# Will this change to a Trainium2 kernel pass its check?

The kernel runs 3 model parts in a row (wan, longf, mobilellm) on the 8 cores of one Trainium2 chip. It is written with Tile and Bass and kept as a source tree under src/, which a build step joins into one file. The check builds it, runs it in the instruction-level simulator with the race detector on, and compares the outputs with a reference. The source before the change passes.

## The change

~~~diff
--- a/src/longf/output.py
+++ b/src/longf/output.py
@@ -8,7 +8,6 @@
     with section(kit, "longf output") as s:
         pe, dve = s.pe, s.dve
         nc.scalar.preload_act_table_set(EXP_SET)
-        warm(kit, s, 4, 12)
         banks = [kit.bank(c)[:, 0:384] for c in range(2)]
         views = [s.weights(f"l_o{i}") for i in range(2)]
         ends = []
--- a/src/longf/project.py
+++ b/src/longf/project.py
@@ -1,7 +1,6 @@
 from src.common.base import ACT
 from src.common.lines import section
 from src.common.rows import pad
-from src.common.warm import warm
 from src.longf import config as C
 PARTS = ((0, 384), (384, 640))
 def pieces(x, f, lo, hi):
@@ -14,7 +13,6 @@
     with section(kit, "longf projections") as s:
         pe, dve, act = s.pe, s.dve, s.act
         w = s.weights("l_qkv")
-        warm(kit, s, 7, 3)
         pad(s, dve, sb["l_mix_all"])
         for lo, hi, u in ((0, 128, slice(C.MAIN, C.OWN)), (128, C.T, slice(0, C.MAIN))):
             out = sb["l_xt"][:, :, lo:hi].rearrange("p f (r u) -> p f r u", r=8)
@@ -44,6 +42,6 @@
             free[i] = dve.did(nc.vector.tensor_copy(sb["l_v"][:, i, :], p))
         s.keep("l_qkv")
         s.finish(dve, sb["l_v"], sb["l_xt"], kit.ps[2], kit.ps[3])
-        s.finish(pe, sb["heat"], sb["ident"], sb["l_x"], sb["l_xt"], sb["ones_sq"], sb["l_brow"])
+        s.finish(pe, sb["l_x"], sb["l_xt"], sb["ones_sq"], sb["l_brow"])
         s.finish(act, sb["l_vecs"], sb["l_bq"])
 
--- a/src/mobilellm/attend.py
+++ b/src/mobilellm/attend.py
@@ -24,7 +24,7 @@
             s.finish(dve, out, n=count)
         return count
     return Unit(
-        q=(sb["m_qb"] if h == 2 else sb["m_qa"])[part, tile], keys=[sb["m_k"][part, 0:128 * i + 128]], values=[sb["m_v"][:, b, :] for b in range(i + 1)],
+        q=(sb["m_qb"] if h == 2 else sb["m_qa"])[part, tile], keys=[sb["m_k"][part, 0:128 * i + 128]], values=[sb["m_raw"][:, b, 256:320] for b in range(i + 1)],
         out=o[part, 0:128], store=store if h else None, masks=[(i, "lower")],
     )
 def run(kit):
@@ -33,5 +33,5 @@
         with section(kit, "mobilellm attention") as s:
             pipe = Attend(kit, s, [unit(kit, s, n) for n in range(12)], False, lambda n: place(n)[2], [(6, 3)] * 2, (0, "m_keep0"))
             pipe.run()
-            pipe.finish(sb["m_qa"], sb["m_qb"], sb["m_k"], sb["m_v"], sb["lower"])
+            pipe.finish(sb["m_qa"], sb["m_qb"], sb["m_k"], sb["m_raw"], sb["lower"])
 
--- a/src/mobilellm/down.py
+++ b/src/mobilellm/down.py
@@ -2,15 +2,17 @@
 from src.common.exchange import swap_and_collect
 from src.common.lines import section
 from src.mobilellm.hidden import KEEP
-def matmuls(kit, s, name, banks):
+def matmuls(kit, s, name, banks, split=0):
     views, ends = [s.weights(f"{name}{i}") for i in range(3)], []
-    for bank, at, n, fresh in banks:
-        for k in range(12):
-            last = kit.nc.tensor.matmul(
-                kit.bank(bank)[:, 0:n], lhsT=kit.sb[f"m_hid{k // 4}"][:, k % 4, :], rhs=views[k // 4][:, k % 4, at:at + n],
-                start=fresh and k == 0, stop=k == 11, skip_group_check=True,
-            )
-        ends.append(s.pe.did(last))
+    for blocks in (range(split), range(split, 12)):
+        for bank, at, n, fresh in banks:
+            for k in blocks:
+                last = kit.nc.tensor.matmul(
+                    kit.bank(bank)[:, 0:n], lhsT=kit.sb[f"m_hid{k // 4}"][:, k % 4, :], rhs=views[k // 4][:, k % 4, at:at + n],
+                    start=fresh and k == 0, stop=k == 11, skip_group_check=True,
+                )
+            if 11 in blocks:
+                ends.append(s.pe.did(last))
     return ends
 def total(kit):
     nc, sb = kit.nc, kit.sb
@@ -35,7 +37,7 @@
     with swap_and_collect(kit, [(sb["m_part_oth"][:], sb["m_part"][:])], lambda: total(kit), every, lambda r: placed(kit, r)):
         with section(kit, "mobilellm down other") as s:
             dve, act = s.dve, s.act
-            ends = matmuls(kit, s, "m_send", ((0, 0, 384, True), (1, 384, 256, True)))
+            ends = matmuls(kit, s, "m_send", ((0, 0, 384, True), (1, 384, 256, True)), 8)
             act.after(s.pe, ends[0])
             act.did(nc.scalar.activation(sb["m_part"][:, 0:384], kit.bank(0)[:, 0:384], ACT.Copy))
             dve.after(s.pe, ends[1])
--- a/src/mobilellm/output.py
+++ b/src/mobilellm/output.py
@@ -11,7 +11,6 @@
     with swap(kit, [(sb["m_xr"][:], lambda t: sb["m_xo"][:, t:t + 4, :])]):
         with section(kit, "mobilellm output") as s:
             pe, dve, act = s.pe, s.dve, s.act
-            warm(kit, s, 0, 10)
             views = [s.weights(f"m_o{a}") for a in range(3)]
             def block(j, a):
                 for k in range(3):
@@ -22,6 +21,7 @@
                 block(j, 0)
                 block(j, 1)
                 nc.tensor.matmul(psum(kit, j), lhsT=sb["ident"][:], rhs=sb["m_yo"][:, j, :], start=False, stop=False)
+            warm(kit, s, 0, 4)
             ready = {}
             for j in OWN:
                 dve.after(pe, pe.did(block(j, 2)))
--- a/src/mobilellm/plan.py
+++ b/src/mobilellm/plan.py
@@ -10,7 +10,7 @@
     ("m_xt", [128, 6, T], BF, "m_qkv", "m_qkv"), ("m_yo", [128, BLOCKS, 128], BF, "m_qkv", "m_o"),
     ("m_ra", [128, 2, 256], BF, "m_qkv", "m_qkv"), ("m_rb", [128, 2, 256], BF, "m_qkv", "m_qkv"), ("m_rot", [128, 4, 6, 64], BF, "m_qkv", "m_qkv"),
     ("m_qa", [128, T], BF, "m_qkv", "m_attn"), ("m_qb", [64, T], BF, "m_qkv", "m_attn"), ("m_k", [128, T], BF, "m_qkv", "m_attn"),
-    ("m_v", [128, 4, 64], BF, "m_qkv", "m_attn"),
+    ("m_raw", [128, 4, 320], BF, "m_qkv", "m_attn"),
     ("m_mix_a", [128, 4, 128], BF, "m_attn", "m_o"), ("m_mix_b", [64, 4, 128], BF, "m_attn", "m_o"),
     ("m_mix_a_all", [128, 6, 128], BF, "m_attn", "m_o"), ("m_mix_b_all", [128, 3, 128], BF, "m_attn", "m_o"),
     ("m_x1", [128, BLOCKS, 128], F32, "m_o", "m_down"), ("m_xo", [128, BLOCKS, 128], BF, "m_o", "m_up"), ("m_xr", [128, 4, 128], BF, "m_o", "m_up"),
--- a/src/mobilellm/project.py
+++ b/src/mobilellm/project.py
@@ -16,16 +16,15 @@
         s.sp.after(*done)
     parts = [(sb["m_yo"][:, lo:hi, :], sb["m_xt"][:, ds(at, hi - lo), ds(pid // 2 * 128, 128)]) for lo, hi, at in ((0, 2, half * 4), (2, 5, half * -2 + 2))]
     s.load("load_j", sb["m_yo"], parts, reads=[sb["m_xt"]])
-def rotate(kit, s, i, p, free):
+def rotate(kit, s, i):
     nc, sb, dve = kit.nc, kit.sb, s.dve
     heads = lambda x: x.rearrange("p (h e) -> p h e", h=4)
-    x, a, b = heads(p[:, 0:256]), heads(sb["m_ra"][:, i % 2, :]), heads(sb["m_rb"][:, i % 2, :])
-    times = lambda out, src, table: dve.did(nc.vector.scalar_tensor_tensor(out=out, in0=src, scalar=sb["m_rstd"][:, i:i + 1], in1=table, op0=ALU.mult, op1=ALU.mult))
-    times(a, x, sb["m_cos2"][:, i, :].unsqueeze(1).to_broadcast([128, 4, 64]))
+    x, a, b = heads(sb["m_raw"][:, i, 0:256]), heads(sb["m_ra"][:, i % 2, :]), heads(sb["m_rb"][:, i % 2, :])
+    dve.did(nc.vector.tensor_tensor(out=a, in0=x, in1=sb["m_cos2"][:, i, :].unsqueeze(1).to_broadcast([128, 4, 64]), op=ALU.mult))
     for half in range(2):
         to, frm = slice(32 * half, 32 * half + 32), slice(32 - 32 * half, 64 - 32 * half)
         sin = sb["m_sin2"][:, i, to].unsqueeze(1).to_broadcast([128, 4, 32])
-        free[i] = times(b[:, :, to], x[:, :, frm], sin)
+        dve.did(nc.vector.tensor_tensor(out=b[:, :, to], in0=x[:, :, frm], in1=sin, op=ALU.mult))
     dve.after(dve)
     rot, twice = sb["m_rot"][:, i, :, :], lambda v: v[:, 3:4, :].to_broadcast([128, 2, 64])
     dve.did(nc.vector.tensor_tensor(out=rot[:, 0:3, :], in0=a[:, 0:3, :], in1=b[:, 0:3, :], op=ALU.add))
@@ -34,10 +33,10 @@
     nc, sb = kit.nc, kit.sb
     with section(kit, "mobilellm projections") as s:
         pe, dve, act = s.pe, s.dve, s.act
-        warm(kit, s, 7, 24)
+        warm(kit, s, 7, 13)
         copied = []
         for f in range(6):
-            line, dst, src = (dve, act)[f % 2], sb["m_xt"][:, f, :].rearrange("p (r u) -> p r u", r=8), sb["m_yt"][:, :, f, :]
+            line, dst, src = act if f in (2, 5) else dve, sb["m_xt"][:, f, :].rearrange("p (r u) -> p r u", r=8), sb["m_yt"][:, :, f, :]
             copied.append((line, line.did(nc.scalar.activation(dst, src, ACT.Copy) if line is act else nc.vector.tensor_copy(dst, src))))
         free, ends = {}, []
         turns = (("m_qa", 0, 128), ("m_k", 256, 128), ("m_qb", 128, 64))
@@ -50,20 +49,18 @@
         for i in range(4):
             p = kit.bank(i % 2)[:, 0:320]
             if i >= 2:
-                pe.after(dve, free[i - 2])
+                pe.after(act, free[i - 2])
             for k in range(6):
                 if i == 0:
                     pe.after(*copied[k])
                 last = nc.tensor.matmul(p, lhsT=sb["m_xt"][:, k, 128 * i:128 * i + 128], rhs=sb["m_wqkv"][:, k, :], start=k == 0, stop=k == 5)
             act.after(pe, pe.did(last))
             if i == 0:
-                there = columns(kit, s)
-                act.after(dve, there)
-                dve.after(dve, there)
+                act.after(dve, columns(kit, s))
                 residual(kit, s, copied)
-            n = act.did(nc.scalar.activation(sb["m_v"][:, i, :], p[:, 256:320], ACT.Copy, scale=sb["m_rstd"][:, i:i + 1]))
-            dve.after(act, n)
-            ends.append(rotate(kit, s, i, p, free))
+            free[i] = act.did(nc.scalar.activation(sb["m_raw"][:, i, :], p, ACT.Copy, scale=sb["m_rstd"][:, i:i + 1]))
+            dve.after(act, free[i])
+            ends.append(rotate(kit, s, i))
             if i >= 2:
                 turn(i - 2)
         turn(2)
@@ -78,7 +75,7 @@
             else:
                 dve.did(nc.vector.tensor_scalar(out=sb[name][:], in0=src, scalar1=C.SCALE, scalar2=None, op0=ALU.mult))
             s.finish(line, sb[name], kit.ps[(4 + j) // 2])
-        s.finish(dve, sb["m_rstd"], kit.ps[1], sb["m_ra"], sb["m_rb"], sb["m_rot"], sb["m_cos2"], sb["m_sin2"], sb["m_yt"], sb["m_xt"], kit.ps[0])
-        s.finish(act, sb["m_v"], kit.ps[0], sb["m_yt"], sb["m_xt"], sb["m_rstd"])
+        s.finish(dve, sb["m_rstd"], kit.ps[1], sb["m_ra"], sb["m_rb"], sb["m_rot"], sb["m_cos2"], sb["m_sin2"], sb["m_yt"], sb["m_xt"], sb["m_raw"])
+        s.finish(act, sb["m_raw"], kit.ps[0], sb["m_yt"], sb["m_xt"], sb["m_rstd"])
         s.finish(pe, sb["m_r_all"], sb["ident_f"], sb["m_xt"], sb["m_wqkv"], sb["m_rot"], sb["ident"], sb["heat"], kit.ps[3])
 
--- a/src/wan/up.py
+++ b/src/wan/up.py
@@ -39,7 +39,7 @@
             freed[m] = act.did(nc.scalar.activation(sb["hid"][rows, m, :], kit.bank(m % 8)[rows, 0:256], ACT.Gelu_apprx_tanh, bias=sb["vecs"][rows, 72 + m:73 + m]))
             if m % 4 == 3 or m == C.HT - 1:
                 for i in range(2):
-                    s.drop(f"w_up{m // 4}_{i}", hold=m == C.HT - 1)
+                    s.drop(f"w_up{m // 4}_{i}", hold=m > 11)
         s.finish(act, sb["hid"], sb["vecs"], *kit.ps)
         s.finish(pe, *(sb[f"h2{o}{c}"] for c in range(3) for o in ("", "_oth")))
 
~~~

## Review

The diff removes warm calls in longf/project.py and longf/output.py, and drops sb["heat"] and sb["ident"] from a finish call. Where do warm, heat and ident appear across src/?

~~~text
$ grep -rnE 'warm|"heat"|"ident"|m_raw|"m_v"|hold=|def finish|def drop|def keep|def section' src
src/wan/down.py:29:def keep_own(kit, half, also=()):
src/wan/down.py:40:            s.drop(name, hold=half == 0)
src/wan/down.py:43:            n = pe.did(nc.tensor.matmul(banks[c], lhsT=sb["ident"][:], rhs=sb[f"part{half}_oth"][:, c * 384:(c + 1) * 384], start=False, stop=True))
src/wan/down.py:49:        s.finish(pe, sb["hid"], sb["brow"], sb["ones_sq"], sb["ident"], sb[f"part{half}_oth"])
src/wan/norm.py:4:from src.common.warm import warm
src/wan/norm.py:34:            warm(kit, s, 2, 8)
src/wan/norm.py:47:            s.finish(s.pe, sb["heat"], kit.ps[1])
src/wan/norm.py:59:                last = nc.tensor.transpose(p[:, a * 128:(a + 1) * 128], tile(kit, 2 * b + a)[:, k * 128:(k + 1) * 128], sb["ident"][:])
src/wan/norm.py:74:        warm(kit, s, 4, 14)
src/wan/norm.py:85:        s.finish(pe, sb["x_half0"], sb["x_half1"], sb["ident"], sb["halves"], sb["mod_a_rows"], sb["heat"], kit.ps[2])
src/wan/cross.py:3:from src.common.warm import warm
src/wan/cross.py:44:            n = dve.did(dve.engine.tensor_scalar(out=sb["diag4"][:, j, :], in0=sb["ident"][:], scalar1=inverse[:, j:j + 1], scalar2=None, op0=ALU.mult))
src/wan/cross.py:85:        warm(kit, s, 2, 6)
src/wan/cross.py:95:        warm(kit, s, 7, 3)
src/wan/cross.py:99:        warm(kit, s, 7, 3)
src/wan/cross.py:104:        s.finish(s.pe, sb["memkv_all"], sb["p2"], sb["p2_t"], sb["heat"], *(sb[f"q2_t{c}"] for c in range(3)))
src/wan/cross.py:105:        s.finish(s.dve, sb["p2_t"], sb["ident"], *(sb[f"q2_t{c}"] for c in range(3)))
src/wan/output.py:27:        s.finish(pe, *(sb[f"mix_all{h}"] for h in range(3)), sb["brow"], sb["ones_sq"], sb["x1_b"], sb["ident"])
src/wan/cross_output.py:5:from src.common.warm import warm
src/wan/cross_output.py:14:            ends = wide(kit, s, "co", list(range(C.KT)), lambda k: sb[f"cmix{k // 4}"][:, k % 4, :], hold=True)
src/wan/cross_output.py:15:            warm(kit, s, 6, 8)
src/wan/cross_output.py:37:                line.after(pe, pe.did(nc.tensor.transpose(p, sb["x2_h"][:, k * 128:(k + 1) * 128], sb["ident"][:])))
src/wan/cross_output.py:47:            s.finish(pe, *(sb[f"cmix{c}"] for c in range(3)), sb["brow"], sb["ones_sq"], sb["x2_h"], sb["ident"], sb["heat"])
src/wan/mod.py:21:        s.drop(n, hold=True)
src/wan/mod.py:41:    pe.did(nc.tensor.transpose(vecs, sb["vec_rows"][:, :], sb["ident"][0:90, 0:90]))
src/wan/mod.py:46:    s.finish(pe, sb["cond_row"], sb["vec_rows"], sb["ident"], sb["ones_sq"])
src/wan/wide.py:3:def wide(kit, s, name, order, lhs, hold=False, tail=6):
src/wan/wide.py:19:            s.drop(f"w_{name}{j // 2}", hold=hold)
src/wan/wide.py:26:        s.drop(f"w_{name}{i}", hold=hold)
src/wan/wide.py:31:        last = kit.nc.tensor.transpose(psum[:, j * 128:(j + 1) * 128], src[:, k * 128:(k + 1) * 128], kit.sb["ident"][:])
src/wan/up.py:42:                    s.drop(f"w_up{m // 4}_{i}", hold=m == C.HT - 1)
src/wan/attention.py:4:from src.common.warm import warm
src/wan/attention.py:26:            warm(kit, s, 6, 4)
src/wan/memkv.py:12:        s.drop(f"w_{name}{i}", hold=True)
src/wan/memkv.py:19:            last = nc.tensor.transpose(p[:, j * 128:(j + 1) * 128], sb["mem"][:, k * 128:(k + 1) * 128], sb["ident"][:])
src/wan/qkv.py:16:        s.drop(f"w_{name}0", hold=name == "v")
src/wan/qkv.py:17:        s.drop(f"w_{name}1", hold=name == "v")
src/wan/qkv.py:66:            s.finish(s.pe, sb["ssq"], sb["ident_f"], sb["ident"])
src/wan/qkv.py:82:    return s.dve.did(kit.nc.vector.tensor_scalar(out=out, in0=kit.sb["ident"][:], scalar1=column, scalar2=None, op0=ALU.mult))
src/wan/qkv.py:109:            s.finish(s.pe, sb["rot"], sb["sum_rows"], sb["pick"], sb["ident"])
(95 lines in all)
~~~

The listing stopped at 40 of 95 lines, all in src/wan, so it did not settle whether longf or mobilellm still use warm or heat; it printed hold values such as wan/up.py:42. Which lines of src/common name warm, heat, m_raw or m_v, and where are section, drop and finish defined?

~~~text
$ grep -rnE 'warm\(|import warm|"heat"|m_raw|"m_v"|hold\b.*:|def (finish|drop|keep|section|load|weights|warm|bank|swap|after|did)|"w_up|w_up|class ' src/common
src/common/warm.py:1:def warm(kit, s, bank, count):
src/common/warm.py:3:        kit.nc.tensor.matmul(kit.bank(bank), lhsT=kit.sb["ident"][:], rhs=kit.sb["heat"][:], start=True, stop=True)
src/common/base.py:16:class Kit:
src/common/base.py:20:    def bank(self, b):
src/common/base.py:24:    def bank16(self, b):
src/common/arena.py:38:class Arena:
src/common/lines.py:2:class Line:
src/common/lines.py:5:    def did(self, inst, by=1):
src/common/lines.py:9:    def after(self, line, n=None):
src/common/lines.py:11:class Section:
src/common/lines.py:17:    def finish(self, line, *tensors, n=None):
src/common/lines.py:19:    def load(self, group, tensor, parts, engine=None, reads=()):
src/common/lines.py:27:    def weights(self, name, line=None):
src/common/lines.py:33:    def drop(self, name, line=None, n=None, hold=False):
src/common/lines.py:37:        if not hold:
src/common/lines.py:52:    def keep(self, *names):
src/common/lines.py:69:def section(kit, name):
src/common/stream.py:2:class Load:
src/common/stream.py:21:class Stream:
src/common/consts.py:6:    ("eps6", [128, 1], F32), ("eps5", [128, 1], F32), ("pick", [72, 9], F32), ("halves", [96, 24], F32), ("heat", [128, 512], BF), ("lower", [128, 128], BF), ("upper", [128, 128], BF),
src/common/consts.py:19:def load_halves(kit, s, engine):
src/common/consts.py:22:def load_pick(kit, s, engine, pid):
src/common/consts.py:28:        fills = (("heat", 0.5), ("ident", 1.0), ("ident_f", 1.0), ("lower", 0.0), ("upper", 0.0), ("ones_sq", 1.0), ("eps6", 1e-6), ("eps5", 1e-5))
src/common/consts.py:37:        for name in ("ones_sq", "heat", "eps6", "eps5"):
src/common/exchange.py:23:def swap(kit, pairs):
src/common/exchange.py:71:def swap_and_collect(kit, pairs, middle, wholes, parts):
src/common/attend.py:2:from src.common.warm import warm
src/common/attend.py:3:class Unit:
src/common/attend.py:7:class Attend:
src/common/attend.py:110:                warm(self.kit, self.s, *self.heat[n])
src/common/attend.py:121:    def finish(self, *read):
src/common/attend.py:125:        s.finish(s.pe, self.probs, kit.sb["ident"], self.turns, kit.sb["heat"], *read)
~~~

The listing shows warm issues a matmul reading ident and heat (src/common/warm.py:3) and Section.drop takes hold at lines.py:33; it found no m_raw in src/common. The diff changes hold in wan/up.py, so what do did, after, finish, drop and hold actually do in lines.py?

~~~text
$ cat -n src/common/lines.py | sed -n '1,80p'
1	from contextlib import contextmanager
2	class Line:
3	    def __init__(self, engine, sem):
4	        self.engine, self.sem, self.n = engine, sem, 0
5	    def did(self, inst, by=1):
6	        inst.then_inc(self.sem, by)
7	        self.n += by
8	        return self.n
9	    def after(self, line, n=None):
10	        self.engine.wait_ge(line.sem, line.n if n is None else n)
11	class Section:
12	    def __init__(self, kit):
13	        nc, sem = kit.nc, kit.sems
14	        self.kit, self.done, self.loaded, self.read, self.groups = kit, {}, {}, {}, {}
15	        self.pe, self.dve, self.act = Line(nc.tensor, sem["pe"]), Line(nc.vector, sem["dve"]), Line(nc.scalar, sem["act"])
16	        self.pool, self.sp = Line(nc.gpsimd, sem["pool"]), Line(nc.sync, sem["sp"])
17	    def finish(self, line, *tensors, n=None):
18	        self.done.setdefault((line.sem, line.n if n is None else n), []).extend(t[:] for t in tensors)
19	    def load(self, group, tensor, parts, engine=None, reads=()):
20	        engine = engine or self.kit.nc.sync
21	        sem = self.kit.sems[group]
22	        entry = self.groups.setdefault(group, [sem, 0, []])
23	        for dst, src in parts:
24	            engine.dma_start(out=dst, in_=src).then_inc(sem, 16)
25	            entry[1] += 16
26	        entry[2] += [tensor, *reads]
27	    def weights(self, name, line=None):
28	        stream = self.kit.stream
29	        slot = stream.slot(name)
30	        if slot in self.loaded:
31	            (line or self.pe).engine.wait_ge(stream.sems[slot], self.loaded[slot])
32	        return stream.get(name)
33	    def drop(self, name, line=None, n=None, hold=False):
34	        stream, line = self.kit.stream, line or self.pe
35	        self.read[stream.slot(name)] = (line, line.n if n is None else n)
36	        stream.release(name)
37	        if not hold:
38	            self.refill()
39	    def refill(self, line=None, n=None, upto=None):
40	        stream = self.kit.stream
41	        if line:
42	            self.sp.after(line, n)
43	        while (slot := stream.free(upto)) is not None:
44	            if slot in self.read:
45	                self.sp.after(*self.read[slot])
46	            self.loaded[slot] = stream.issue(self.loaded.get(slot, 0))
47	    def prefetch(self, count):
48	        stream = self.kit.stream
49	        for _ in range(count):
50	            slot = stream.free(None)
51	            self.loaded[slot] = stream.issue()
52	    def keep(self, *names):
53	        stream = self.kit.stream
54	        for name in names:
55	            self.read[stream.slot(name)] = (self.pe, self.pe.n)
56	    def close(self):
57	        stream = self.kit.stream
58	        for slot, (line, n) in self.read.items():
59	            if slot not in self.loaded:
60	                self.finish(line, stream.slots[slot], n=n)
61	        for line in (self.pe, self.dve, self.act, self.pool, self.sp):
62	            if line.n:
63	                self.done.setdefault((line.sem, line.n), [])
64	        for sem, n, tensors in self.groups.values():
65	            self.done.setdefault((sem, n), []).extend(t[:] for t in tensors)
66	        for slot, n in self.loaded.items():
67	            self.done.setdefault((stream.sems[slot], n), []).append(stream.slots[slot][:])
68	@contextmanager
69	def section(kit, name):
70	    s = Section(kit)
71	    with kit.tc.tile_critical(name=name, done=s.done):
72	        yield s
73	        s.close()
~~~

Section.drop refills unless hold is set (lines.py:37-38), refill issues on sync after the slot's last reader (lines.py:43-46), and close finishes read slots that were not loaded in the section (58-60). The new hold at wan/up.py:42 leaves more slots unfilled, so does stream.py require a name to be issued before weights asks for it, and what order do slots take?

~~~text
$ cat -n src/common/stream.py | sed -n '1,80p'
1	from src.common.arena import RING_SLOTS, SLOT_BYTES
2	class Load:
3	    def __init__(self, name, shape, parts, whole=False):
4	        size = 2
5	        for d in shape:
6	            size *= d
7	        assert size <= SLOT_BYTES, (name, size)
8	        self.name, self.shape, self.parts, self.whole = name, shape, parts, whole
9	PIECE = 512
10	WHOLE = 1537
11	def pieces(dst, src):
12	    n = dst.shape[-1]
13	    parts = -(-n // PIECE)
14	    if parts == 1 or n % parts or n >= WHOLE:
15	        return [(dst, src)]
16	    size = n // parts
17	    at = (slice(None),) * (len(dst.shape) - 1)
18	    return [(dst[(*at, slice(i * size, (i + 1) * size))], src[(*at, slice(i * size, (i + 1) * size))]) for i in range(parts)]
19	def block(name, src, shape, whole=False):
20	    return Load(name, shape, lambda view: [(view, src)], whole)
21	class Stream:
22	    def __init__(self, kit, loads):
23	        self.nc, self.slots, self.loads = kit.nc, kit.sb.ring, loads
24	        self.at = {load.name: i for i, load in enumerate(loads)}
25	        assert len(self.at) == len(loads)
26	        self.issued, self.released = 0, 0
27	        self.sems = [kit.tc.alloc_semaphore(f"slot{i}") for i in range(RING_SLOTS)]
28	    def view(self, i):
29	        load = self.loads[i]
30	        n = 1
31	        for d in load.shape:
32	            n *= d
33	        flat = self.slots[i % RING_SLOTS][:, 0:n]
34	        dims = " ".join(f"d{j}" for j in range(len(load.shape)))
35	        return flat.rearrange(f"p ({dims}) -> p {dims}", **{f"d{j}": d for j, d in enumerate(load.shape)})
36	    def issue(self, count=0):
37	        i = self.issued
38	        load = self.loads[i]
39	        for dst, src in (piece for pair in load.parts(self.view(i)) for piece in ([pair] if load.whole else pieces(*pair))):
40	            self.nc.sync.dma_start(out=dst, in_=src).then_inc(self.sems[i % RING_SLOTS], 16)
41	            count += 16
42	        self.issued += 1
43	        return count
44	    def slot(self, name):
45	        return self.at[name] % RING_SLOTS
46	    def free(self, upto):
47	        ready = self.issued < min(self.at[upto] if upto else len(self.loads), self.released + RING_SLOTS)
48	        return self.issued % RING_SLOTS if ready else None
49	    def release(self, name):
50	        assert self.at[name] == self.released, (name, self.loads[self.released].name)
51	        self.released += 1
52	    def get(self, name):
53	        i = self.at[name]
54	        assert self.released <= i < self.issued, (name, i, self.released, self.issued)
55	        return self.view(i)
~~~

Stream.get asserts that a name lies between released and issued (stream.py:52-55), so a held refill fails that assert where a name is asked for before its load is issued; wan/down is still to be compared. The diff rewrites rotate and drops a wait in mobilellm/project.py: what were the rstd wait and the bank reuse wait before?

~~~text
$ cat -n src/mobilellm/project.py | sed -n '1,80p'
1	from src.common.base import ACT, ALU, ds
2	from src.common.lines import section
3	from src.common.warm import warm
4	from src.mobilellm import config as C
5	def columns(kit, s):
6	    sb, p = kit.sb, kit.bank(3)[:, 0:4]
7	    row = sb["m_r_all"][:].rearrange("p r u -> p (r u)")
8	    for i in range(4):
9	        last = kit.nc.tensor.matmul(p[:, i:i + 1], lhsT=row[0:1, 128 * i:128 * i + 128], rhs=sb["ident_f"][0:1, 0:1], start=True, stop=True)
10	    s.dve.after(s.pe, s.pe.did(last))
11	    return s.dve.did(kit.nc.vector.tensor_copy(sb["m_rstd"][:], p))
12	def residual(kit, s, copied):
13	    sb, pid = kit.sb, kit.pid_sp
14	    half = pid % 2
15	    for done in copied[-2:]:
16	        s.sp.after(*done)
17	    parts = [(sb["m_yo"][:, lo:hi, :], sb["m_xt"][:, ds(at, hi - lo), ds(pid // 2 * 128, 128)]) for lo, hi, at in ((0, 2, half * 4), (2, 5, half * -2 + 2))]
18	    s.load("load_j", sb["m_yo"], parts, reads=[sb["m_xt"]])
19	def rotate(kit, s, i, p, free):
20	    nc, sb, dve = kit.nc, kit.sb, s.dve
21	    heads = lambda x: x.rearrange("p (h e) -> p h e", h=4)
22	    x, a, b = heads(p[:, 0:256]), heads(sb["m_ra"][:, i % 2, :]), heads(sb["m_rb"][:, i % 2, :])
23	    times = lambda out, src, table: dve.did(nc.vector.scalar_tensor_tensor(out=out, in0=src, scalar=sb["m_rstd"][:, i:i + 1], in1=table, op0=ALU.mult, op1=ALU.mult))
24	    times(a, x, sb["m_cos2"][:, i, :].unsqueeze(1).to_broadcast([128, 4, 64]))
25	    for half in range(2):
26	        to, frm = slice(32 * half, 32 * half + 32), slice(32 - 32 * half, 64 - 32 * half)
27	        sin = sb["m_sin2"][:, i, to].unsqueeze(1).to_broadcast([128, 4, 32])
28	        free[i] = times(b[:, :, to], x[:, :, frm], sin)
29	    dve.after(dve)
30	    rot, twice = sb["m_rot"][:, i, :, :], lambda v: v[:, 3:4, :].to_broadcast([128, 2, 64])
31	    dve.did(nc.vector.tensor_tensor(out=rot[:, 0:3, :], in0=a[:, 0:3, :], in1=b[:, 0:3, :], op=ALU.add))
32	    return dve.did(nc.vector.tensor_tensor(out=rot[:, 4:6, :], in0=twice(a), in1=twice(b), op=ALU.add))
33	def run(kit):
34	    nc, sb = kit.nc, kit.sb
35	    with section(kit, "mobilellm projections") as s:
36	        pe, dve, act = s.pe, s.dve, s.act
37	        warm(kit, s, 7, 24)
38	        copied = []
39	        for f in range(6):
40	            line, dst, src = (dve, act)[f % 2], sb["m_xt"][:, f, :].rearrange("p (r u) -> p r u", r=8), sb["m_yt"][:, :, f, :]
41	            copied.append((line, line.did(nc.scalar.activation(dst, src, ACT.Copy) if line is act else nc.vector.tensor_copy(dst, src))))
42	        free, ends = {}, []
43	        turns = (("m_qa", 0, 128), ("m_k", 256, 128), ("m_qb", 128, 64))
44	        def turn(i):
45	            pe.after(dve, ends[i])
46	            flat = sb["m_rot"][:, i, :, :].rearrange("p h e -> p (h e)")
47	            for j, (name, lo, n) in enumerate(turns):
48	                last = nc.tensor.transpose(kit.bank16(4 + j)[0:n, 128 * i:128 * i + 128], flat[:, lo:lo + n], sb["ident"][:])
49	            return last
50	        for i in range(4):
51	            p = kit.bank(i % 2)[:, 0:320]
52	            if i >= 2:
53	                pe.after(dve, free[i - 2])
54	            for k in range(6):
55	                if i == 0:
56	                    pe.after(*copied[k])
57	                last = nc.tensor.matmul(p, lhsT=sb["m_xt"][:, k, 128 * i:128 * i + 128], rhs=sb["m_wqkv"][:, k, :], start=k == 0, stop=k == 5)
58	            act.after(pe, pe.did(last))
59	            if i == 0:
60	                there = columns(kit, s)
61	                act.after(dve, there)
62	                dve.after(dve, there)
63	                residual(kit, s, copied)
64	            n = act.did(nc.scalar.activation(sb["m_v"][:, i, :], p[:, 256:320], ACT.Copy, scale=sb["m_rstd"][:, i:i + 1]))
65	            dve.after(act, n)
66	            ends.append(rotate(kit, s, i, p, free))
67	            if i >= 2:
68	                turn(i - 2)
69	        turn(2)
70	        warm(kit, s, 7, 3)
71	        n = pe.did(turn(3))
72	        for j, (name, lo, width) in enumerate(turns):
73	            line = act if j == 1 else dve
74	            line.after(pe, n)
75	            src = kit.bank16(4 + j)[0:width, 0:512]
76	            if j == 1:
77	                act.did(nc.scalar.activation(sb[name][:], src, ACT.Copy))
78	            else:
79	                dve.did(nc.vector.tensor_scalar(out=sb[name][:], in0=src, scalar1=C.SCALE, scalar2=None, op0=ALU.mult))
80	            s.finish(line, sb[name], kit.ps[(4 + j) // 2])
~~~

The diff replaces m_v [128, 4, 64] by m_raw [128, 4, 320] in mobilellm/plan.py, which is larger by 2048 bytes per partition in bf16. Where does arena.py place such tiles?

~~~text
$ cat -n src/common/arena.py | sed -n '1,75p'
1	from src.common.base import BF, F32, U8, nbytes
2	ARENA_BYTES = 206 * 1024
3	RING_SLOTS, SLOT_BYTES = 18, 6144
4	PAD = 64
5	FAR = 5
6	def round_up(n):
7	    return (n + PAD - 1) // PAD * PAD
8	def plan(rows, stages, base):
9	    for far in range(FAR, 0, -1):
10	        out = place(rows, stages, base, far)
11	        if not isinstance(out, str):
12	            return out
13	    raise AssertionError(out)
14	def place(rows, stages, base, far):
15	    at = {s: i for i, s in enumerate(stages)}
16	    size_of = lambda r: round_up(nbytes(r[1], r[2]))
17	    life = lambda r: at[r[4]] - at[r[3]] + 1
18	    todo = sorted(rows, key=lambda r: (life(r) < len(stages), -life(r) * size_of(r), r[0]))
19	    placed, out = [], {}
20	    for name, shape, dtype, first, last in todo:
21	        lo, hi, size = at[first], at[last], round_up(nbytes(shape, dtype))
22	        assert lo <= hi and name not in out, name
23	        best = None
24	        for offset in sorted({0, *(o + s for o, s, _, _ in placed), *(o - size for o, _, _, _ in placed)}):
25	            if offset < 0 or offset + size > base:
26	                continue
27	            gap = far
28	            for o, s, a, b in placed:
29	                if o < offset + size and offset < o + s:
30	                    gap = min(gap, a - hi if a > hi else lo - b)
31	            if gap > 0 and (best is None or gap > best[0]):
32	                best = (gap, offset)
33	        if not best:
34	            return f"{name}: no {size} bytes at {first}..{last}"
35	        placed.append((best[1], size, lo, hi))
36	        out[name] = (best[1], shape, dtype)
37	    return out
38	class Arena:
39	    def __init__(self, ctx, nc, rows, groups, stages):
40	        region = ctx.enter_context(nc.sbuf_tensor("arena", [128, ARENA_BYTES], U8))
41	        base = nc.lookup_mloc(region).addr
42	        self.ring = [
43	            nc.alloc_sbuf_tensor_at(f"ring{i}", [128, SLOT_BYTES // 2], BF, offset=base + i * SLOT_BYTES)
44	            for i in range(RING_SLOTS)
45	        ]
46	        at, self.of, named = RING_SLOTS * SLOT_BYTES, {}, {r[0]: r for r in rows}
47	        for group in groups:
48	            size = 0
49	            for name in group:
50	                _, shape, dtype, _, _ = named.pop(name)
51	                self.of[name] = nc.alloc_sbuf_tensor_at(name, list(shape), dtype, offset=base + at)
52	                size = max(size, round_up(nbytes(shape, dtype)))
53	            at += size
54	        for name, (offset, shape, dtype) in plan(list(named.values()), stages, ARENA_BYTES - at).items():
55	            self.of[name] = nc.alloc_sbuf_tensor_at(name, list(shape), dtype, offset=base + at + offset)
56	        self.ps = [ctx.enter_context(nc.psum_tensor(f"ps{i}", [128, 1024], F32)) for i in range(4)]
57	    def __getitem__(self, name):
58	        return self.of[name]
~~~

In arena.py:14-37 rows get offsets by declared stage lives, so m_raw cannot share bytes with another row of m_qkv..m_attn; project.py shows PE waiting on dve's free[i-2] at 53. The diff moves warm on bank 0 in mobilellm/output.py behind accumulating matmuls; does psum(kit, j) ever select bank 0?

~~~text
$ cat -n src/mobilellm/output.py | sed -n '1,60p'
1	from src.common.base import ACT
2	from src.common.exchange import swap
3	from src.common.lines import section
4	from src.common.warm import warm
5	from src.mobilellm import config as C
6	from src.mobilellm.hidden import OWN, Hidden, gain
7	def psum(kit, j):
8	    return kit.bank(3 + j)[:, 0:128]
9	def run(kit):
10	    nc, sb = kit.nc, kit.sb
11	    with swap(kit, [(sb["m_xr"][:], lambda t: sb["m_xo"][:, t:t + 4, :])]):
12	        with section(kit, "mobilellm output") as s:
13	            pe, dve, act = s.pe, s.dve, s.act
14	            warm(kit, s, 0, 10)
15	            views = [s.weights(f"m_o{a}") for a in range(3)]
16	            def block(j, a):
17	                for k in range(3):
18	                    x = sb["m_mix_b_all"][:, k, :] if a == 2 else sb["m_mix_a_all"][:, 3 * a + k, :]
19	                    last = nc.tensor.matmul(psum(kit, j), lhsT=views[a][:, k, 128 * j:128 * j + 128], rhs=x, start=a == 0 and k == 0, stop=a == 2 and k == 2)
20	                return last
21	            for j in OWN:
22	                block(j, 0)
23	                block(j, 1)
24	                nc.tensor.matmul(psum(kit, j), lhsT=sb["ident"][:], rhs=sb["m_yo"][:, j, :], start=False, stop=False)
25	            ready = {}
26	            for j in OWN:
27	                dve.after(pe, pe.did(block(j, 2)))
28	                act.after(dve, dve.did(nc.vector.tensor_copy(sb["m_xo"][:, j, :], psum(kit, j))))
29	                ready[j] = (act, act.did(nc.scalar.activation(sb["m_xg"][:, j, :], psum(kit, j), ACT.Copy, scale=gain(kit, j))))
30	            s.finish(dve, sb["m_xo"])
31	            s.finish(act, sb["m_xg"], sb["l_vecs"])
32	            for i in range(3):
33	                s.drop(f"m_o{i}", hold=True)
34	            hidden = Hidden(kit, s)
35	            hidden.batch(0, OWN, ready)
36	            for j in OWN:
37	                dve.after(*ready[j])
38	                copied = dve.did(nc.vector.tensor_copy(sb["m_x1"][:, j, :], psum(kit, j)))
39	            act.after(dve, copied)
40	            squared = act.did(nc.scalar.activation(sb["m_sq"][:], sb["m_x1"][:], ACT.Square))
41	            pe.after(dve, copied)
42	            hidden.batch(1, OWN)
43	            pe.after(act, squared)
44	            hidden.squares(OWN)
45	            hidden.seeds()
46	            s.keep(*(f"m_up{k}" for k in OWN))
47	            s.finish(dve, kit.ps[1], kit.ps[2], kit.ps[3], sb["m_x1"])
48	            s.finish(act, sb["m_sq"], sb["m_x1"])
49	            s.finish(pe, sb["m_mix_a_all"], sb["m_mix_b_all"], sb["m_yo"], sb["m_x1"], sb["m_sq"], sb["m_xg"], sb["ident"], sb["ident_f"], sb["ones_sq"], sb["heat"], *kit.ps)
~~~

psum(kit, j) is bank 3 + j (output.py:7-8) and BLOCKS of j come from OWN, so the moved warm on bank 0 meets no accumulating psum there; Hidden is constructed later at line 34. The diff also splits the matmuls over m_hid tiles in mobilellm/down.py, which imports hidden.py. Which banks does Hidden use?

~~~text
$ cat -n src/mobilellm/hidden.py | sed -n '1,75p'
1	from src.mobilellm import config as C
2	OWN, OTHER = range(C.BLOCKS), range(C.BLOCKS, C.KT)
3	KEEP = ((6, 0, 3), (7, 3, 2))
4	def gain(kit, k):
5	    return kit.sb["l_vecs"][:, 35 + k:36 + k]
6	class Hidden:
7	    def __init__(self, kit, s):
8	        self.kit, self.s, self.views = kit, s, {}
9	    def scaled(self, k):
10	        sb = self.kit.sb
11	        return sb["m_xg"][:, k, :] if k in OWN else sb["m_xrg"][:, k - C.BLOCKS, :]
12	    def squared(self, k):
13	        sb = self.kit.sb
14	        return sb["m_sq"][:, k, :] if k in OWN else sb["m_sqr"][:, k - C.BLOCKS, :]
15	    def batch(self, b, blocks, ready={}):
16	        for k in blocks:
17	            if k not in self.views:
18	                self.views[k] = self.s.weights(f"m_up{k}")
19	            if k in ready:
20	                self.s.pe.after(*ready[k])
21	            for a in range(2):
22	                for m in range(4):
23	                    at = 512 * b + 128 * m
24	                    last = self.kit.nc.tensor.matmul(
25	                        self.kit.bank(2 * b + a)[:, 128 * m:128 * m + 128], lhsT=self.views[k][:, a, at:at + 128], rhs=self.scaled(k),
26	                        start=k == 0 and m == 0, stop=k == C.KT - 1, skip_group_check=True,
27	                    )
28	        return self.s.pe.did(last)
29	    def squares(self, blocks):
30	        for k in blocks:
31	            last = self.kit.nc.tensor.matmul(self.kit.bank(4)[:, 0:128], lhsT=self.kit.sb["ones_sq"][:], rhs=self.squared(k), start=k == 0, stop=k == C.KT - 1)
32	        return self.s.pe.did(last)
33	    def seeds(self):
34	        sb = self.kit.sb
35	        for bank, first, n in KEEP:
36	            for j in range(n):
37	                out = self.kit.bank(bank)[:, 128 * j:128 * j + 128]
38	                last = self.kit.nc.tensor.matmul(out, lhsT=sb["m_x1"][:, first + j, :], rhs=sb["ident_f"][:], start=j == 0, stop=False, skip_group_check=True)
39	        return self.s.pe.did(last)
~~~

In output.py, Hidden uses banks 0-3 in batch (hidden.py:25), bank 4 in squares and banks 6 and 7 in seeds, and its k == 0, m == 0 start follows the moved warm on PE; m_hid writers were not shown. The diff now hands m_raw slices as values to Attend; how does src/common/attend.py use values and finish reads?

~~~text
$ cat -n src/common/attend.py | sed -n '66,127p'
66	        back = 1 if self.wide else 2
67	        if n >= back:
68	            for line, count in self.emptied[n - back]:
69	                pe.after(line, count)
70	        t, prob, ends = self.turned_at(n), self.prob(n), {}
71	        for b in range(u.width // 128):
72	            last = pe.engine.matmul(t[:, b * 128:(b + 1) * 128], lhsT=prob[:, b * 128:(b + 1) * 128], rhs=self.kit.sb["diag"][:, n % 3, :], start=True, stop=True)
73	            if b == 3:
74	                ends[512] = pe.did(last)
75	        ends[u.width] = self.turned[n] = ends.get(u.width) or pe.did(last)
76	        out = self.turns[:, n % 3, 0:u.width]
77	        split = [(act, 0, 512), (dve, 512, 1024)] if self.wide and n % 2 else [(act, 0, u.width)]
78	        self.emptied[n] = []
79	        for line, lo, hi in split:
80	            if n >= 3:
81	                line.after(pe, self.mixed[n - 3])
82	            line.after(pe, ends[hi])
83	            copy = line.engine.activation(out[:, lo:hi], t[:, lo:hi], ACT.Copy) if line is act else line.engine.tensor_copy(out[:, lo:hi], t[:, lo:hi])
84	            self.emptied[n].append((line, line.did(copy)))
85	    def mix(self, n):
86	        pe, u = self.s.pe, self.units[n]
87	        bank = self.out_bank(n)
88	        if bank in self.freed:
89	            pe.after(self.s.dve, self.freed[bank])
90	        for line, count in self.emptied[n]:
91	            pe.after(line, count)
92	        blocks = len(u.values)
93	        for b, v in enumerate(u.values):
94	            rhs = self.turns[:, n % 3, b * 128:(b + 1) * 128]
95	            last = pe.engine.matmul(u.out, lhsT=v, rhs=rhs, start=b == 0, stop=b == blocks - 1)
96	        self.mixed[n] = pe.did(last)
97	        if u.store:
98	            self.s.dve.after(pe, self.mixed[n])
99	            self.freed[bank] = u.store(self.s.dve)
100	    def run(self):
101	        last = len(self.units) - 1
102	        self.s.act.engine.preload_act_table_set(EXP_SET)
103	        for n in range(last + 4):
104	            for m in ([n] if self.wide else [0, 1] if n == 0 else [n + 1]):
105	                if m <= last:
106	                    self.scores(m)
107	            if n == self.refill[0]:
108	                self.s.refill(self.s.pe, self.scored[n], self.refill[1])
109	            if n < len(self.heat):
110	                warm(self.kit, self.s, *self.heat[n])
111	            if 0 <= n - 1 <= last:
112	                self.exp(n - 1)
113	            if 0 <= n - 2 <= last:
114	                self.diagonal(n - 2)
115	            if n <= last:
116	                self.top(n)
117	            if 0 <= n - 2 <= last:
118	                self.turn(n - 2)
119	            if 0 <= n - 3 <= last:
120	                self.mix(n - 3)
121	    def finish(self, *read):
122	        kit, s = self.kit, self.s
123	        s.finish(s.dve, kit.sb["att_stat"], kit.sb["diag"], *kit.ps, kit.sb["ident"], self.turns)
124	        s.finish(s.act, self.probs, self.turns, *kit.ps)
125	        s.finish(s.pe, self.probs, kit.sb["ident"], self.turns, kit.sb["heat"], *read)
~~~

attend.py:93-95 answers that each value is only a PE lhsT, and finish(*read) registers the names under PE (line 125), so m_raw is covered there. Next from the wan/up.py hunk: which weight loads do up and down issue, with which hold, refill or HT, so that Stream.get at stream.py:54 can be counted?

~~~text
$ grep -rnE '(block|Load)\(f?"|w_(up|down)|w_dn|HT\b.*=|^KT|KT, |refill\(|prefetch\(|\.keep\(|drop\(|weights\(|HT\)|wide\(kit|keep_own\(' src/wan
src/wan/down.py:9:        for m in range(C.HT):
src/wan/down.py:18:            views = [s.weights(f"w_down{half}_{i}") for i in range(5)]
src/wan/down.py:28:            s.keep(*(f"w_down{half}_{i}" for i in range(5)))
src/wan/down.py:29:def keep_own(kit, half, also=()):
src/wan/down.py:34:        views = [s.weights(f"w_down{half}_{i}") for i in range(5)]
src/wan/down.py:39:        for name in (*(f"w_down{half}_{i}" for i in range(5)), *also):
src/wan/down.py:40:            s.drop(name, hold=half == 0)
src/wan/norm.py:78:        s.refill(dve, ready, "w_o5")
src/wan/query.py:9:    ends = wide(kit, s, "cq", list(range(C.KT)), lambda k: sb[f"x1_t{k // 4}"][:, k % 4, :])
src/wan/config.py:2:KT, HEADS, G, TILES = 12, 3, 384, 4
src/wan/config.py:5:HT = 18
src/wan/config.py:10:    "wan_w_mod": (GROUPED, None), "wan_cond": (None, GROUPED), "wan_mem": ("hbm", None), "wan_w_up": (None, "hbm"), "wan_b_up": ("hbm",), "wan_w_down": ("hbm", None),
src/wan/output.py:11:        ends = wide(kit, s, "o", ORDER, lambda k: block(kit, k), True, 4)
src/wan/output.py:12:        s.refill(pe, ends[0])
src/wan/cross_output.py:14:            ends = wide(kit, s, "co", list(range(C.KT)), lambda k: sb[f"cmix{k // 4}"][:, k % 4, :], hold=True)
src/wan/plan.py:2:from src.wan.config import D, G, H, HALF, HEADS, HT, KT, TILES
src/wan/plan.py:3:STAGES = ["w_mod", "w_ln", "w_qkv", "w_attn", "w_mix", "w_o", "w_cq", "w_cross", "w_co", "w_up", "w_down", "w_out"]
src/wan/plan.py:6:    ("vec_rows", [90, 128], BF, "w_mod", "w_mod"), ("vecs", [128, 90], F32, "w_mod", "w_up"),
src/wan/plan.py:11:    ("mem", [128, D], BF, "w_mod", "w_qkv"), ("mem_t", [128, KT, 128], BF, "w_qkv", "w_qkv"),
src/wan/plan.py:17:    *((f"x_half{j}", [128, 2, D], BF, "w_mod", "w_ln") for j in range(2)), ("ln_stat", [128, 84], F32, "w_ln", "w_ln"), *((f"h_t{b}", [128, KT, 256], BF, "w_ln", "w_qkv") for b in range(2)),
src/wan/plan.py:36:    ("x2_h", [128, D], BF, "w_co", "w_co"), *((f"h2{o}{c}", [128, 4, 128], BF, "w_co", "w_up") for c in range(3) for o in ("", "_oth")),
src/wan/plan.py:37:    ("hid", [128, HT, 256], BF, "w_up", "l_o"), ("x2g", [128, HALF], F32, "w_down", "l_o"),
src/wan/plan.py:38:    *((f"part{i}{o}", [128, HALF], BF, "w_down", "l_o") for i in range(2) for o in ("", "_oth")),
src/wan/plan.py:39:    *((f"y0_{h}", [128, HALF], BF, "w_down", "l_up") for h in ("lo", "hi")),
src/wan/mod.py:14:    views = [s.weights(n) for n in names]
src/wan/mod.py:21:        s.drop(n, hold=True)
src/wan/wide.py:3:def wide(kit, s, name, order, lhs, hold=False, tail=6):
src/wan/wide.py:5:    def weights(j):
src/wan/wide.py:7:            views[j // 2] = s.weights(f"w_{name}{j // 2}")
src/wan/wide.py:10:        w = weights(j)[:, j % 2, c * 512:(c + 1) * 512]
src/wan/wide.py:19:            s.drop(f"w_{name}{j // 2}", hold=hold)
src/wan/wide.py:26:        s.drop(f"w_{name}{i}", hold=hold)
src/wan/up.py:13:        def weights(m):
src/wan/up.py:16:                views[b] = [s.weights(f"w_up{b}_{i}") for i in range(2)]
src/wan/up.py:19:            w, p = weights(m), kit.bank(m % 8)[block(m), 128 * t:128 * t + 128]
src/wan/up.py:26:        for m in range(C.HT):
src/wan/up.py:36:                s.refill(pe, n)
src/wan/up.py:42:                    s.drop(f"w_up{m // 4}_{i}", hold=m == C.HT - 1)
src/wan/weights.py:9:        return [block(f"w_{name}{i}", rows(w, 6 * i, 6), (6, G)) for i in range(2)]
src/wan/weights.py:11:    first = [block(f"w_mod_a{k // 2}", rows(w_a, k, n), (n, D)) for k, n in ((0, 2), (2, 1))]
(52 lines in all)
~~~

HT is 18 (config.py:5) and down reads five w_down loads per half (wan/down.py:18, 34); half 0 drops are held (line 40). Longf follows with l_qkv and l_o named in the diff. Which longf lines ask for, drop or keep weights, refill, or use warm, heat or ident after the removals?

~~~text
$ grep -rnE 'warm|heat|"ident"|weights\(|drop\(|\.keep\(|keep_own|refill\(|block\(f?"|Load\(f?"|hold=|kit\.ps\[|s\.finish\(pe' src/longf
src/longf/down.py:5:from src.common.warm import warm
src/longf/down.py:20:                views[k // 4] = s.weights(f"l_down{k // 4}")
src/longf/down.py:24:                s.drop(f"l_down{k // 4}", hold=True)
src/longf/down.py:29:        warm(kit, s, 4, 12)
src/longf/down.py:45:        s.finish(dve, sb["m_rs"], sb["y1"], sb["l_z"], sb["l_x1"], sb["l_gm"], sb["l_bm"], sb["l_stat"], kit.ps[0], kit.ps[2])
src/longf/down.py:47:        s.finish(pe, sb["l_hid"], sb["ident"], sb["ones_sq"], sb["l_brow"], sb["y1"], sb["l_stat"], sb["ident_f"], sb["heat"], kit.ps[2])
src/longf/output.py:4:from src.common.warm import warm
src/longf/output.py:11:        warm(kit, s, 4, 12)
src/longf/output.py:13:        views = [s.weights(f"l_o{i}") for i in range(2)]
src/longf/output.py:23:        s.drop("l_o0", hold=True)
src/longf/output.py:24:        s.drop("l_o1", hold=True)
src/longf/output.py:25:        s.refill(upto="m_up6")
src/longf/output.py:26:        warm(kit, s, 4, 6)
src/longf/output.py:32:        s.finish(dve, sb["l_x1"], sb["l_z"], sb["l_res"], sb["l_ga"], sb["l_ba"], sb["l_stat"], kit.ps[0])
src/longf/output.py:33:        s.finish(pe, sb["l_mix_all"], sb["l_x1b"], sb["ident"], sb["ones_sq"], sb["l_brow"], sb["heat"], kit.ps[2])
src/longf/project.py:4:from src.common.warm import warm
src/longf/project.py:16:        w = s.weights("l_qkv")
src/longf/project.py:17:        warm(kit, s, 7, 3)
src/longf/project.py:30:                    s.refill(pe)
src/longf/project.py:33:                s.finish(act, sb[name], kit.ps[a])
src/longf/project.py:45:        s.keep("l_qkv")
src/longf/project.py:46:        s.finish(dve, sb["l_v"], sb["l_xt"], kit.ps[2], kit.ps[3])
src/longf/project.py:47:        s.finish(pe, sb["heat"], sb["ident"], sb["l_x"], sb["l_xt"], sb["ones_sq"], sb["l_brow"])
src/longf/enter.py:23:        s.pe.did(kit.nc.tensor.transpose(p, kit.sb["l_rows"][:, :], kit.sb["ident"][0:44, 0:44]))
src/longf/enter.py:28:        s.finish(s.dve, kit.sb["l_vecs"], kit.sb["l_bq"], kit.ps[3])
src/longf/enter.py:29:        s.finish(s.pe, kit.sb["l_rows"], kit.sb["ident"])
src/longf/enter.py:41:                    last = nc.tensor.transpose(p[:, (f - 3 * j) * 128:(f - 3 * j + 1) * 128], y0[:, f * 128:(f + 1) * 128], sb["ident"][:])
src/longf/enter.py:48:                s.finish(line, sb["l_xs"], kit.ps[2])
src/longf/enter.py:49:            s.finish(s.pe, y0, sb["ident"])
src/longf/up.py:13:                w = s.weights(f"l_up{m // 4}")
src/longf/up.py:22:                s.drop(f"l_up{m // 4}", hold=True)
src/longf/up.py:23:                s.refill(upto="m_up6")
src/longf/up.py:25:        s.finish(pe, sb["l_x1t0"], sb["l_x1t1"])
src/longf/weights.py:11:    out.append(Load("l_qkv", (KT, 3, 128), qkv))
src/longf/weights.py:18:    out += [Load(f"l_o{i}", (4, D), output(i)) for i in range(2)]
src/longf/weights.py:19:    out += [block(f"l_up{i}", ins["longf_w_up"][:, 512 * i:512 * i + 512].rearrange("(k p) c -> p k c", p=128), (KT, 512)) for i in range(6)]
src/longf/weights.py:20:    out += [block(f"l_down{i}", ins["longf_w_down"][512 * i:512 * i + 512, :].rearrange("(k p) c -> p k c", p=128), (4, D)) for i in range(6)]
~~~

In longf, output.py:26 keeps a warm, so heat stays read; project.py has ident and heat in its finish and its removed warm; refills stand at project.py:30, output.py:25 and up.py:23. From the plan.py hunk and hold: which rows live into m_qkv or m_attn beside m_raw, and where is keep_own called?

~~~text
$ grep -rnE '", "m_[a-z]+"\)|STAGES =|Arena\(|keep_own\(|(block|Load)\(f"w_(down|up)|w_down\{|Stream\(|\("(m_qkv|m_wqkv|heat)"|stages\b.*GROUP|GROUPS' src
src/landing.py:1:GROUPS = (
src/landing.py:6:    ("mix_all0", "h2_oth0", "part0_oth", "m_mix_b_all"), ("mix_all1", "h2_oth1", "part1_oth", "m_xr"), ("mix_all2", "h2_oth2", "m_part_oth"),
src/wan/down.py:18:            views = [s.weights(f"w_down{half}_{i}") for i in range(5)]
src/wan/down.py:28:            s.keep(*(f"w_down{half}_{i}" for i in range(5)))
src/wan/down.py:29:def keep_own(kit, half, also=()):
src/wan/down.py:34:        views = [s.weights(f"w_down{half}_{i}") for i in range(5)]
src/wan/down.py:39:        for name in (*(f"w_down{half}_{i}" for i in range(5)), *also):
src/wan/plan.py:3:STAGES = ["w_mod", "w_ln", "w_qkv", "w_attn", "w_mix", "w_o", "w_cq", "w_cross", "w_co", "w_up", "w_down", "w_out"]
src/wan/plan.py:29:    ("diag", [128, 3, 128], BF, "w_attn", "m_attn"), ("att_stat", [128, 16], F32, "w_attn", "m_attn"),
src/wan/weights.py:19:        out += [block(f"w_up{b}_{i}", rows(ins["wan_w_up"], 6 * i, 6)[:, :, c:c + n], (6, n)) for i in range(2)]
src/wan/weights.py:23:        out += [block(f"w_down{half}_{i}", rows(w, 4 * i, 4)[:, :, cols], (4, HALF), True) for i in range(4)]
src/wan/weights.py:25:        out.append(Load(f"w_down{half}_4", (2, HALF), last))
src/mobilellm/config.py:2:GROUPS, BLOCKS, WIDE, HALF = 6, 5, 640, 1536
src/mobilellm/plan.py:3:STAGES = ["m_in", "m_qkv", "m_attn", "m_o", "m_up", "m_down", "m_out"]
src/mobilellm/plan.py:5:    ("m_wqkv", [128, 6, 320], BF, "l_up", "m_qkv"),
src/mobilellm/plan.py:7:    ("m_cos2", [128, 4, 64], BF, "l_up", "m_qkv"), ("m_sin2", [128, 4, 64], BF, "l_up", "m_qkv"),
src/mobilellm/plan.py:8:    ("m_ys", [128, 6, OWN], BF, "l_down", "m_in"), ("m_yt", [128, 8, 6, OWN], BF, "l_down", "m_qkv"),
src/mobilellm/plan.py:9:    ("m_rs", [1, OWN], F32, "l_down", "m_in"), ("m_r_all", [1, 8, OWN], F32, "l_down", "m_qkv"), ("m_rstd", [128, 4], F32, "m_qkv", "m_qkv"),
src/mobilellm/plan.py:10:    ("m_xt", [128, 6, T], BF, "m_qkv", "m_qkv"), ("m_yo", [128, BLOCKS, 128], BF, "m_qkv", "m_o"),
src/mobilellm/plan.py:11:    ("m_ra", [128, 2, 256], BF, "m_qkv", "m_qkv"), ("m_rb", [128, 2, 256], BF, "m_qkv", "m_qkv"), ("m_rot", [128, 4, 6, 64], BF, "m_qkv", "m_qkv"),
src/mobilellm/plan.py:12:    ("m_qa", [128, T], BF, "m_qkv", "m_attn"), ("m_qb", [64, T], BF, "m_qkv", "m_attn"), ("m_k", [128, T], BF, "m_qkv", "m_attn"),
src/mobilellm/plan.py:13:    ("m_v", [128, 4, 64], BF, "m_qkv", "m_attn"),
src/mobilellm/plan.py:14:    ("m_mix_a", [128, 4, 128], BF, "m_attn", "m_o"), ("m_mix_b", [64, 4, 128], BF, "m_attn", "m_o"),
src/mobilellm/plan.py:15:    ("m_mix_a_all", [128, 6, 128], BF, "m_attn", "m_o"), ("m_mix_b_all", [128, 3, 128], BF, "m_attn", "m_o"),
src/mobilellm/plan.py:16:    ("m_x1", [128, BLOCKS, 128], F32, "m_o", "m_down"), ("m_xo", [128, BLOCKS, 128], BF, "m_o", "m_up"), ("m_xr", [128, 4, 128], BF, "m_o", "m_up"),
src/mobilellm/plan.py:17:    ("m_xg", [128, BLOCKS, 128], BF, "m_o", "m_up"), ("m_sq", [128, BLOCKS, 128], BF, "m_o", "m_up"),
src/mobilellm/plan.py:18:    ("m_xrg", [128, 4, 128], BF, "m_up", "m_up"), ("m_sqr", [128, 4, 128], BF, "m_up", "m_up"), ("m_norm", [128, 128], F32, "m_up", "m_up"),
src/mobilellm/plan.py:19:    ("m_gate", [128, 2, 512], F32, "m_up", "m_up"), ("m_up", [128, 2, 512], F32, "m_up", "m_up"), ("m_sg", [128, 2, 512], BF, "m_up", "m_up"),
src/mobilellm/plan.py:20:    *((f"m_hid{b}", [128, 4, 128], BF, "m_up", "m_out") for b in range(3)), ("m_part", [128, WIDE], BF, "m_down", "m_out"), ("m_part_oth", [128, WIDE], BF, "m_down", "m_out"),
src/mobilellm/plan.py:21:    ("y2_0", [128, 384], BF, "m_out", "m_out"), ("y2_1", [128, 256], BF, "m_out", "m_out"),
src/mobilellm/plan.py:22:    ("y2_all0", [128, 4, 640], BF, "m_down", "m_out"), ("y2_all1", [128, 4, 512], BF, "m_down", "m_out"),
src/mobilellm/enter.py:21:        w = s.weights("m_qkv", s.dve)
src/mobilellm/enter.py:28:        s.drop("m_qkv", s.dve, hold=True)
src/mobilellm/up.py:35:            gate, up, sg = (sb[name][:, b % 2, :] for name in ("m_gate", "m_up", "m_sg"))
src/mobilellm/weights.py:11:    out.append(Load("m_qkv", (KT, 320), qkv))
src/mobilellm/attend.py:8:    if me >= C.GROUPS:
src/mobilellm/attend.py:32:    with deliver(kit, [sb["m_mix_a_all"][:], sb["m_mix_b_all"][:]], lambda me: sends(kit, me), C.GROUPS):
src/schedule.py:17:GROUPS_OF_LOADS = ("load_a", "load_c0", "load_x0", "load_x1", "load_b", "load_c", "load_d", "load_e", "load_f", "load_g", "load_h", "load_i", "load_j")
src/schedule.py:63:    down.keep_own(kit, 0)
src/schedule.py:74:    down.keep_own(kit, 1, ("l_qkv",))
(56 lines in all)
~~~

The last grep shows keep_own at schedule.py:63 and 74, with l_qkv dropped by the second, and the m_ rows alive in m_qkv and m_attn. The joined load order and the bytes that all rows together need of the arena (206 * 1024 per partition, arena.py:2) were not printed, so both stay open in part.

## Verdict

1. Bank reuse: before, PE waited for DVE's last read of p (project.py:28, 53). Now ACT copies p to m_raw, the rewritten rotate reads m_raw, and PE waits for ACT's free[i-2]; dve.after(act) orders those reads. ACT still waits for columns, whose m_rstd DVE no longer reads.
2. Copies: f=4 on DVE and f=5 on ACT are the last on each line, so residual's waits cover all six; closed.
3. m_raw: PE reads it as lhsT (attend.py:93-95), and finish registers it (125). arena.py:29-31 refuses overlapping lives. The m_qkv rows printed look small; the full total was not computed, so out of memory stays open but unlikely.
4. Moved warm writes bank 0; psum is banks 3 upward (output.py:8), and Hidden starts bank 0 later. Closed.
5. Down split: each bank starts at k=0, and its did follows k=11. No wait stands inside; closed on those lines.
6. Wan up hold: the last four slots stay empty. Refill after m=11 allows 6+18=24 loads from w_up's first (stream.py:47); 10 w_up, 10 w_down, l_qkv and two l_o make 23, so get likely holds before project.py:30 refills. Slots that were read but not loaded in the section are finished at lines.py:58-60. The joined load order was not printed: weighed as open, and the heaviest risk.
7. Longf: output.py:26 keeps heat used; project.py names ident only in finish. Closed.
8. One more bf16 rounding likely stays in tolerance. Outcome: passes.

Forecast: passes.

## The check

~~~text
tile_stack_wan_longf_mobilellm.py: 50 modules, 2244 lines
Relative error of output 0 in the simulator: 2.557e-03
Relative error of output 1 in the simulator: 4.775e-03
Relative error of output 2 in the simulator: 5.967e-03
1 passed
~~~

## What the pass rests on

The check passed with relative errors of 2.557e-03, 4.775e-03 and 5.967e-03, so the answer passes held; the pass does not show which wait matters. In mobilellm/project.py the reuse of banks 0 and 1 now rests on pe.after(act, free[i - 2]). What does the check report when just that wait is taken away?

In src/mobilellm/project.py, bank i % 2 takes the product of block i. The ACT activation that copies p to m_raw reads it, and pe.after(act, free[i - 2]) makes PE wait for that read before block i overwrites the bank. At i == 2 the earlier PE waits on ACT in the loop, pe.after(*copied[k]) for k = 2 and 5, cover the copies into m_xt but not free[0], and turn(0) comes after these matmuls. At i == 3, turn(0) covers free[0] through DVE but not free[1]. Without the wait the PE write and the ACT read of the same PSUM are unordered, so the race detector should report RaceCondition.

~~~diff
--- a/src/mobilellm/project.py
+++ b/src/mobilellm/project.py
@@ -49,7 +49,7 @@
         for i in range(4):
             p = kit.bank(i % 2)[:, 0:320]
             if i >= 2:
-                pe.after(act, free[i - 2])
+                pass
             for k in range(6):
                 if i == 0:
                     pe.after(*copied[k])
~~~

The build should succeed, and the simulator should stop in the mobilellm projections section with RaceCondition from the race detector, likely on the PSUM of bank 0 between the PE matmul of block 2 and the ACT read of block 0.

~~~text
tile_stack_wan_longf_mobilellm.py: 50 modules, 2244 lines
E   concourse.bass_interp.WorkerRaceCondition: Worker process crashed during simulation: 2 (exit code 1), 3 (exit code 1), 4 (exit code 1), 5 (exit code 1), 6 (exit code 1), 7 (exit code 1), 8 (exit code 1)
E   Worker 2 raised bass_rust.PsumBankConflict: PSUM bank conflict (core 1): PE WRITE(ps0) and the earlier Activation READ(ps0) both use PSUM bank 0, partitions 0-31, and nothing orders them: the earlier instruction is Activation instruction #213 and engine PE is only synchronized with Activation instructions through #212. Two engines may not access one 2048-byte PSUM bank within the same 32-partition quadrant at the same time, reads included and whether or not their bytes overlap (here partitions 0-127 on Activation and 0-127 on PE): the bank is one single-ported RAM per partition and the hardware does not arbitrate. On trn2 the NEFF runs to completion and NRT reports TRAINIUM_NC_ERROR_TYPE_PSUM_COLLISION (NRT_EXEC_COMPLETED_WITH_ERR, code 1004), a colliding read can return corrupted data and a colliding Activation or DVE write is mostly dropped; measured for every pairing of a PE write, an Activation read or write and a DVE read or write in one block, clean across quadrants and across banks. Order the two with a semaphore wait, or put them on different banks. (neuron-cc's scheduler
E   Prior Instruction I-5263 : ACT Activation wait:S[DMAHOSTGEN1_88]>=144 out=[dt.bfloat16@timed_kernel/m_raw_189_set:[[1280, 128], [1, 320]]] in=[dt.float32@ps0_set:[[1024, 128], [1, 320]], 0, dt.float32@timed_kernel/m_rstd_283_set:[[4, 128], [1, 1]], 0] func=ActivationFunctionType.Copy  update:S[act]++1 layer=timed_kernel
E   Current Instruction I-5286 :  PE Matmult out=[dt.float32@ps0_set:[[1024, 128], [1, 320]]] in=[dt.bfloat16@timed_kernel/m_wqkv_153_set:[[1920, 128], [1, 320]], dt.bfloat16@timed_kernel/m_xt_181_set+256:[[3072, 128], [1, 128]]] start_tensor_calc=True stop_tensor_calc=False tile_size=(128, 128) tile_position=(0, 0)  layer=timed_kernel
E   Prior READ AP: PhysicalAccessPattern(ap=[[1024, 128], [1, 320]], offset=0, dtype=dt.float32, dynamic_ap_info=None, memref='ps0', memsetref='ps0_set', shape_register=None, bass_ap=None)
E   Current WRITE AP: PhysicalAccessPattern(ap=[[1024, 128], [1, 320]], offset=0, dtype=dt.float32, dynamic_ap_info=None, memref='ps0', memsetref='ps0_set', shape_register=None, bass_ap=None)
E   Prior Instruction Traceback:
E     File "test_sim_stack_wan_longf_mobilellm.py", line 1161, in test_tile_stack_wan_longf_mobilellm
E       _rtest()
E     File "test_sim_stack_wan_longf_mobilellm.py", line 867, in test_tile_stack_wan_longf_mobilellm
E       _ret = tile_stack_wan_longf_mobilellm_kernel(tc, ins, outs)
E     File "src/main.py:7, in tile_stack_wan_longf_mobilellm_kernel
E       schedule__run(tc, ins, outs)
E     File "src/schedule.py:121, in schedule__run
E       schedule__mobilellm_layer(kit, y0_hi)
E     File "src/schedule.py:88, in schedule__mobilellm_layer
E       mobilellm_project__run(kit)
E     File "src/mobilellm/project.py:61, in mobilellm_project__run
E       free[i] = act.did(nc.scalar.activation(sb["m_raw"][:, i, :], p, common_base__ACT.Copy, scale=sb["m_rstd"][:, i:i + 1]))
E   Current Instruction Traceback:
E     File "test_sim_stack_wan_longf_mobilellm.py", line 1161, in test_tile_stack_wan_longf_mobilellm
E       _rtest()
E     File "test_sim_stack_wan_longf_mobilellm.py", line 867, in test_tile_stack_wan_longf_mobilellm
E       _ret = tile_stack_wan_longf_mobilellm_kernel(tc, ins, outs)
E     File "src/main.py:7, in tile_stack_wan_longf_mobilellm_kernel
E       schedule__run(tc, ins, outs)
E     File "src/schedule.py:121, in schedule__run
E       schedule__mobilellm_layer(kit, y0_hi)
E     File "src/schedule.py:88, in schedule__mobilellm_layer
E       mobilellm_project__run(kit)
E     File "src/mobilellm/project.py:56, in mobilellm_project__run
E       last = nc.tensor.matmul(p, lhsT=sb["m_xt"][:, k, 128 * i:128 * i + 128], rhs=sb["m_wqkv"][:, k, :], start=k == 0, stop=k == 5)
E   (The other workers' errors are in this exception's `raised`, and on stderr.)
1 failed
~~~

## Why

In src/mobilellm/project.py of the changed kernel ACT copies bank i % 2 into m_raw and rotate reads m_raw instead of the bank; pe.after(act, free[i - 2]) holds block i's matmuls until ACT has read block i - 2. With just that wait removed, worker 2 raised PsumBankConflict: the PE write to ps0, bank 0, was unordered with ACT instruction #213, the copy into m_raw, because PE was synchronized with ACT through #212 only. The runs do not isolate the held w_up drops, the split in mobilellm/down.py, the moved or removed warm calls, or m_raw's placement. In both passing versions PE waited, before reusing bank 0 or 1 in this loop, for the engine that read it last, DVE before and ACT after; without that wait the changed kernel failed.

Read before the verdict: src/common/lines.py:1-80, src/common/stream.py:1-80, src/mobilellm/project.py:1-80, src/common/arena.py:1-75, src/mobilellm/output.py:1-60, src/mobilellm/hidden.py:1-75, src/common/attend.py:66-127.
